# Will this change to a Trainium2 kernel pass its check?

The kernel runs 3 model parts in a row (beit, qwen317, starcoder3) on the 8 cores of one Trainium2 chip. It is written with Tile and Bass and kept as a source tree under src/, which a build step joins into one file. The check builds it, runs it in the instruction-level simulator with the race detector on, and compares the outputs with a reference. The source before the change passes.

## The change

~~~diff
--- a/src/schedule.py
+++ b/src/schedule.py
@@ -203,22 +203,23 @@
     return at
 def star_mlp(k, at):
     nc, s, t = k.nc, k.s, k.t
-    w, n, step = at.w, at.n, [at]
+    w = at.w
+    for h in range(2):
+        s_mlp.block(k, w, 0, h, 17)
+    turned = at.n
+    at = s_mlp.turn(k, at._replace(w=w + 1), 0, w)
+    norm.table(k)
+    n = at.n
+    at = s_tok.arrive_sum(k, q_tok.leave(k, at, 1, 16), 1, n)
     y1_done = (s.fn[n % 4], n // 4 + 1)
-    def leave():
-        step[0] = s_tok.arrive_sum(k, q_tok.leave(k, step[0], 1, 16), 1, n)
-    s_mlp.block(k, w, 0, 0, 17)
-    s_mlp.block(k, w, 0, 1, 17, leave)
-    at = s_tok.arrive_center(k, step[0]._replace(w=w + 1), 1)
-    turned = at.n
-    at = s_mlp.turn(k, at, 0, w)
-    norm.table(k)
-    at = s_tok.arrive_finish(k, at, 1, 18)
     for eng in (nc.scalar, nc.vector):
         for x in (15, 16):
             eng.wait_ge(s.sent[x], 16)
     nc.gpsimd.wait_ge(s.credit[1], 16)
-    for i in range(3):
+    at = s_tok.arrive_center(k, at, 1)
+    at = s_mlp.down(k, at, 0, 0, turned, 21)
+    at = s_tok.arrive_finish(k, at, 1, 18)
+    for i in (1, 2):
         at = s_mlp.down(k, at, 0, i, turned, 21 + i)
     at = b_mlp.leave(k, at, (12,), (0, 1, 2))
     at = rows(k, at, t.by[:], t.brows[:], (s.nd, at.dve), (by_act, by_dve))
--- a/src/starcoder3/mlp.py
+++ b/src/starcoder3/mlp.py
@@ -1,22 +1,18 @@
 from src.common import exchange
 from src.common.arena import narrow16, wide
 from src.common.evac import by_act, by_dve
-from src.common.matmul import accumulate, accumulate_begin, flip
+from src.common.matmul import accumulate, flip
 from src.common.stream import landed
 from src.common.types import AF
 from src.starcoder3.plan import up_weight
-def block(k, w, m, h, x, between=None):
+def block(k, w, m, h, x):
     nc, s, t = k.nc, k.s, k.t
     bank, cols = wide(k, w)[:, 512 * h:512 * h + 384], slice(384 * h, 384 * h + 384)
     if h == 0:
         nc.tensor.wait_ge(s.got[x], 16)
         landed(k, nc.tensor, "sup0", "sup1")
         nc.tensor.wait_ge(s.fw[w % 2], 2 * (w // 2))
-    left, right = lambda j: (t.shall0, t.shall1)[m][:, :, j], lambda j: up_weight(k, j, cols)
-    if between is not None:
-        accumulate_begin(k, bank, left, right, 12)
-        between()
-    accumulate(k, bank, left, right, 24, t.srow[:, cols], 12 * (between is not None)).then_inc(s.pw, 1)
+    accumulate(k, bank, lambda j: (t.shall0, t.shall1)[m][:, :, j], lambda j: up_weight(k, j, cols), 24, t.srow[:, cols]).then_inc(s.pw, 1)
     nc.scalar.wait_ge(s.pw, 2 * w + 1 + h)
     nc.scalar.activation(t.shr[:, m, cols], bank, AF.Gelu_apprx_tanh).then_inc(s.fw[w % 2], 1)
 def turn(k, at, m, made):
~~~

## Review

The change reorders star_mlp in src/schedule.py: turn now comes before the token leave and arrival, and the first down comes between arrive_center and arrive_finish. The question here is what star_mlp and its neighbours look like in the old source, and which helper modules they call.

~~~text
$ cat -n src/schedule.py | sed -n '150,229p'
150	        warm(k, at.n, 6)
151	        at = q_attn.mix(k, at, m, u + 2 * m)
152	        warm(k, at.n, 2)
153	        n = at.n - 1
154	        if m == 1:
155	            at = q_tok.enter_sum(k, at, 0, 10)
156	        if m == 0:
157	            for eng in (nc.scalar, nc.vector):
158	                for x in (5, 6):
159	                    eng.wait_ge(s.sent[x], 16)
160	        at = q_attn.project(k, at, m, n, 10 + m)
161	    done = (s.pw, 2 * at.w)
162	    at = q_tok.enter_finish(k, at, 0, 13)
163	    n = at.n
164	    at = b_mlp.up(k, at, 2, 4)
165	    b_mlp.activate(k, 4, n, before)
166	    at = mlp_down(k, at, 2, 4, n, 2)
167	    sent = at.w - 1
168	    return q_tok.enter_sum(k, at, 1, 11), done, sent
169	def qwen_mlp(k, at, attention_done, beit_down):
170	    nc, s, t = k.nc, k.s, k.t
171	    stream.issue(k, qwen.loads(k, 4, (s.got[13], 16)))
172	    stream.issue(k, star.loads(k, 0, (attention_done,)))
173	    stream.issue(k, star.loads(k, 1, ((s.got[15], 16),)))
174	    w = at.w
175	    for i in range(2):
176	        for h in range(2):
177	            q_mlp.block(k, w + i, w, 0, i, h, 13)
178	            if i == h == 0:
179	                norm.table(k)
180	                at = q_tok.enter_finish(k, at, 1, 14)
181	    at = q_mlp.down(k, at._replace(w=w + 2), 0, w + 1, 10)
182	    q_attn.send(k, 15, 0, (at.w - 2, at.w - 1))
183	    nc.gpsimd.wait_ge(s.got[15], 16)
184	    b_mlp.send(k, 12, (0, 1, 2), [beit_down])
185	    w = at.w
186	    for h in range(2):
187	        q_mlp.block(k, w, w, 1, 0, h, 14)
188	    q_mlp.block(k, w + 1, w, 1, 1, 0, 14)
189	    norm.table(k)
190	    n = at.n
191	    at = s_tok.arrive_sum(k, q_tok.leave(k, at, 0, 15), 0, n)
192	    step = [at]
193	    def center():
194	        step[0] = s_tok.arrive_center(k, step[0], 0)
195	    q_mlp.block(k, w + 1, w, 1, 1, 1, 14, center)
196	    at = s_tok.arrive_finish(k, step[0]._replace(w=w + 2), 0, 17)
197	    stream.issue(k, star.loads(k, 2, ((s.pw, 2 * at.w), (s.got[17], 16))))
198	    at = q_mlp.down(k, at, 1, w + 1, 11)
199	    nc.gpsimd.wait_ge(s.sent[12], 16)
200	    q_attn.send(k, 16, 1, (at.w - 2, at.w - 1))
201	    nc.gpsimd.wait_ge(s.pw, 2 * at.w)
202	    exchange.grant(k, 1)
203	    return at
204	def star_mlp(k, at):
205	    nc, s, t = k.nc, k.s, k.t
206	    w, n, step = at.w, at.n, [at]
207	    y1_done = (s.fn[n % 4], n // 4 + 1)
208	    def leave():
209	        step[0] = s_tok.arrive_sum(k, q_tok.leave(k, step[0], 1, 16), 1, n)
210	    s_mlp.block(k, w, 0, 0, 17)
211	    s_mlp.block(k, w, 0, 1, 17, leave)
212	    at = s_tok.arrive_center(k, step[0]._replace(w=w + 1), 1)
213	    turned = at.n
214	    at = s_mlp.turn(k, at, 0, w)
215	    norm.table(k)
216	    at = s_tok.arrive_finish(k, at, 1, 18)
217	    for eng in (nc.scalar, nc.vector):
218	        for x in (15, 16):
219	            eng.wait_ge(s.sent[x], 16)
220	    nc.gpsimd.wait_ge(s.credit[1], 16)
221	    for i in range(3):
222	        at = s_mlp.down(k, at, 0, i, turned, 21 + i)
223	    at = b_mlp.leave(k, at, (12,), (0, 1, 2))
224	    at = rows(k, at, t.by[:], t.brows[:], (s.nd, at.dve), (by_act, by_dve))
225	    y0 = (at.n - 2, at.n - 1)
226	    w = at.w
227	    s_mlp.block(k, w, 1, 0, 18)
228	    at = rows(k, at, t.qy[:], t.qrows[:32, :2048], y1_done, (by_act, by_dve))
229	    for n in (at.n - 4, at.n - 3):
~~~

The lines showed the old star_mlp, which calls s_mlp.block, q_tok.leave, s_tok.arrive_sum, arrive_center, arrive_finish and s_mlp.turn and down. The question for this look is what block, turn and down in src/starcoder3/mlp.py read, write, wait for and increment.

~~~text
$ cat -n src/starcoder3/mlp.py | sed -n '1,80p'
1	from src.common import exchange
2	from src.common.arena import narrow16, wide
3	from src.common.evac import by_act, by_dve
4	from src.common.matmul import accumulate, accumulate_begin, flip
5	from src.common.stream import landed
6	from src.common.types import AF
7	from src.starcoder3.plan import up_weight
8	def block(k, w, m, h, x, between=None):
9	    nc, s, t = k.nc, k.s, k.t
10	    bank, cols = wide(k, w)[:, 512 * h:512 * h + 384], slice(384 * h, 384 * h + 384)
11	    if h == 0:
12	        nc.tensor.wait_ge(s.got[x], 16)
13	        landed(k, nc.tensor, "sup0", "sup1")
14	        nc.tensor.wait_ge(s.fw[w % 2], 2 * (w // 2))
15	    left, right = lambda j: (t.shall0, t.shall1)[m][:, :, j], lambda j: up_weight(k, j, cols)
16	    if between is not None:
17	        accumulate_begin(k, bank, left, right, 12)
18	        between()
19	    accumulate(k, bank, left, right, 24, t.srow[:, cols], 12 * (between is not None)).then_inc(s.pw, 1)
20	    nc.scalar.wait_ge(s.pw, 2 * w + 1 + h)
21	    nc.scalar.activation(t.shr[:, m, cols], bank, AF.Gelu_apprx_tanh).then_inc(s.fw[w % 2], 1)
22	def turn(k, at, m, made):
23	    n = at.n
24	    k.nc.tensor.wait_ge(k.s.fw[made % 2], 2 * (made // 2) + 2)
25	    flip(k, n, k.t.shr[:, m, :], 6)
26	    by_dve(k, k.t.shidt[:, m, :], narrow16(k, n)[:, :768], (k.s.pn, n + 1), k.s.fn[n % 4])
27	    return at._replace(n=n + 1)
28	def down(k, at, m, i, turned, x):
29	    nc, s, t, w = k.nc, k.s, k.t, at.w
30	    landed(k, nc.tensor, f"sdown{i}")
31	    nc.tensor.wait_ge(s.fn[turned % 4], turned // 4 + 1)
32	    nc.tensor.wait_ge(s.fw[w % 2], 2 * (w // 2))
33	    for h in range(2):
34	        cols, half = slice(1024 * i + 512 * h, 1024 * i + 512 * h + 512), slice(512 * h, 512 * h + 512)
35	        accumulate(k, wide(k, w)[:, half], lambda c: t.shidt[:, m, c * 128:c * 128 + 128], lambda c: t.sdown_w[:, c, cols], 6).then_inc(s.pw, 1)
36	        (by_act if h else by_dve)(k, t.spart[:, m, cols], wide(k, w)[:, half], (s.pw, 2 * w + 1 + h), s.fw[w % 2])
37	    nc.gpsimd.wait_ge(s.fw[w % 2], 2 * (w // 2) + 2)
38	    piece = slice(1024 * i, 1024 * i + 1024)
39	    exchange.scatter(k, x, t.sgot[:, m:m + 1, piece], t.spart[:, m:m + 1, piece])
40	    return at._replace(w=w + 1)
~~~

The lines of src/schedule.py showed which helpers star_mlp calls but not where the token helpers are defined. The question for this look is in which files arrive_sum, arrive_center, arrive_finish, leave, rows and flip are defined.

~~~text
$ grep -rnE 'def (arrive_sum|arrive_center|arrive_finish|leave|rows|flip|table|wide|narrow16|landed|accumulate|accumulate_begin|by_act|by_dve|down|grant|enter_sum|center|finish)\b|as (s_tok|q_tok|s_mlp|b_mlp)' src
src/starcoder3/tokens.py:7:def arrive_sum(k, at, m, n):
src/starcoder3/tokens.py:15:def arrive_center(k, at, m):
src/starcoder3/tokens.py:17:def arrive_finish(k, at, m, x):
src/starcoder3/tokens.py:24:def leave(k, at, m, i, x_in, x_out):
src/starcoder3/mlp.py:28:def down(k, at, m, i, turned, x):
src/qwen317/tokens.py:12:def enter_sum(k, at, m, x):
src/qwen317/tokens.py:29:def leave(k, at, m, x_in):
src/qwen317/mlp.py:26:def down(k, at, m, made, sent):
src/schedule.py:2:from src.beit import attention as b_attn, mlp as b_mlp, plan as beit, qkv as b_qkv, residual as b_res
src/schedule.py:11:from src.qwen317 import attention as q_attn, mlp as q_mlp, plan as qwen, qkv as q_qkv, tables, tokens as q_tok
src/schedule.py:12:from src.starcoder3 import mlp as s_mlp, plan as star, tokens as s_tok
src/schedule.py:38:def finish(k):
src/schedule.py:193:    def center():
src/schedule.py:208:    def leave():
src/common/norm.py:4:def table(k):
src/common/arena.py:22:def wide(k, w):
src/common/arena.py:27:def narrow16(k, n):
src/common/stream.py:14:def landed(k, eng, *names):
src/common/evac.py:1:def by_act(k, out, bank, full, free):
src/common/evac.py:4:def by_dve(k, out, bank, full, free):
src/common/rows.py:2:def rows(k, at, y, out, ready, copies):
src/common/vectors.py:11:def wide(v, c):
src/common/matmul.py:2:def accumulate(k, out, left, right, n, row=None, first=0):
src/common/matmul.py:9:def accumulate_begin(k, out, left, right, n):
src/common/matmul.py:12:def flip(k, n, rows, count):
src/common/exchange.py:10:def grant(k, c):
src/beit/mlp.py:11:def enter_sum(k, at, x_in, tiles):
src/beit/mlp.py:47:def down(k, at, m, i, turned, sent):
src/beit/mlp.py:62:def leave(k, at, x_in, tiles):
~~~

The lines of src/schedule.py ended within star_mlp after the rows calls. The question for this look is how the rest of star_mlp uses n, turned and the counts.

~~~text
$ cat -n src/schedule.py | sed -n '226,290p'
226	    w = at.w
227	    s_mlp.block(k, w, 1, 0, 18)
228	    at = rows(k, at, t.qy[:], t.qrows[:32, :2048], y1_done, (by_act, by_dve))
229	    for n in (at.n - 4, at.n - 3):
230	        nc.scalar.wait_ge(s.fn[n % 4], n // 4 + 1)
231	    nc.scalar.copy(t.qrows[:32, 2048:], t.qrows[:32, :1024]).then_inc(s.res2, 1)
232	    for n in (*y0, *range(at.n - 4, at.n)):
233	        nc.gpsimd.wait_ge(s.fn[n % 4], n // 4 + 1)
234	    send_rows(k, ((19, k.y[0], t.brows[:]), (20, k.y[1], t.qrows[:32, :2048])))
235	    s_mlp.block(k, w, 1, 1, 18)
236	    landed(k, nc.tensor, "sbias")
237	    nc.tensor.wait_ge(s.res2, 1)
238	    turned = at.n
239	    at = s_mlp.turn(k, at._replace(w=w + 1), 1, w)
240	    for i in range(3):
241	        at = s_mlp.down(k, at, 1, i, turned, 24 + i)
242	        at = s_tok.leave(k, at, 0, i, 21 + i, 27 + i)
243	    for i in range(3):
244	        at = s_tok.leave(k, at, 1, i, 24 + i, 30 + i)
~~~

The lines showed that turn flips t.shr into the narrow bank of n and that down waits on s.fn of turned and on s.fw, and star_mlp ends at line 244. The question for this look is which banks, waits and increments arrive_sum, arrive_center and arrive_finish use.

~~~text
$ cat -n src/starcoder3/tokens.py | sed -n '1,60p'
1	from src.common import exchange, norm
2	from src.common.arena import wide
3	from src.common.evac import by_act, by_dve
4	from src.common.types import OP
5	from src.qwen317.plan import vec
6	from src.qwen317.tokens import spread
7	def arrive_sum(k, at, m, n):
8	    nc, s, t = k.nc, k.s, k.t
9	    own = slice(16 * m, 16 * m + 16)
10	    nc.gpsimd.wait_ge(s.fn[n % 4], n // 4 + 1)
11	    nc.gpsimd.tensor_copy(t.sx[:, own, 16:], t.qy[:, own, :8]).then_inc(s.res, 1)
12	    nc.vector.tensor_copy(t.sx[:, own, :16], t.qy[:, own, :]).then_inc(s.nd, 1)
13	    nc.vector.wait_ge(s.res, m + 1)
14	    return norm.ln_sum(k, at._replace(dve=at.dve + 1), t.sx[:, own, :])
15	def arrive_center(k, at, m):
16	    return norm.ln_center(k, at, k.t.sx[:, 16 * m:16 * m + 16, :], 3072)
17	def arrive_finish(k, at, m, x):
18	    nc, s, t = k.nc, k.s, k.t
19	    own = slice(16 * m, 16 * m + 16)
20	    at = norm.ln_finish(k, at, vec(k, "starcoder3_g_m"), vec(k, "starcoder3_b_m"), 3072, 1, t.shs[:, own, :])
21	    nc.gpsimd.wait_ge(s.nd, at.dve)
22	    exchange.gather(k, x, spread((t.shall0, t.shall1)[m][:]), t.shs[:, own, :].rearrange("p (m t) c -> p m (t c)", t=16))
23	    return at
24	def leave(k, at, m, i, x_in, x_out):
25	    nc, s, t, w = k.nc, k.s, k.t, at.w
26	    nc.tensor.wait_ge(s.fw[w % 2], 2 * (w // 2))
27	    for last in (False, True):
28	        if last:
29	            nc.tensor.wait_ge(s.got[x_in], 16)
30	        for h in range(2):
31	            bank = wide(k, w)[:16, 512 * h:512 * h + 512]
32	            cols = slice(1024 * i + 512 * h, 1024 * i + 512 * h + 512)
33	            if last:
34	                nc.tensor.matmul(bank, t.sel[:], t.sgot[:, m, cols], start=False, stop=True).then_inc(s.pw, 1)
35	            else:
36	                nc.tensor.matmul(bank, t.pick[:, 16 * m:16 * m + 16], t.qrows[:, cols], start=True, stop=False)
37	    for h in range(2):
38	        half = slice(512 * h, 512 * h + 512)
39	        (by_act if h else by_dve)(k, t.srows[:, 3 * m + i, half], wide(k, w)[:16, half], (s.pw, 2 * w + 1 + h), s.fw[w % 2])
40	    nc.gpsimd.wait_ge(s.fw[w % 2], 2 * (w // 2) + 2)
41	    exchange.gather_tokens(k, x_out, getattr(t, f"sout{3 * m + i}")[:], t.srows[:, 3 * m + i, :])
42	    return at._replace(w=w + 1)
~~~

The grep placed q_tok.leave at line 29 of src/qwen317/tokens.py. The question for this look is what leave waits for, what it reads and writes, and which count it returns.

~~~text
$ cat -n src/qwen317/tokens.py | sed -n '1,60p'
1	from src.common import exchange, norm
2	from src.common.matmul import fold
3	from src.common.types import OP
4	from src.qwen317.plan import vec
5	def arrive(k, at, x, y):
6	    nc, s, t = k.nc, k.s, k.t
7	    at = norm.rms_finish(k, at, y, None, 1024, 0, t.qzs[:])
8	    nc.gpsimd.wait_ge(s.nd, at.dve)
9	    exchange.gather(k, x, spread(t.qz[:]), t.qzs[:].rearrange("p (m t) c -> p m (t c)", t=16))
10	    nc.vector.tensor_copy(t.qx[:].rearrange("p t (h j) -> p t h j", h=2), y.unsqueeze(2).to_broadcast([128, 32, 2, 8])).then_inc(s.nd, 1)
11	    return at._replace(dve=at.dve + 1)
12	def enter_sum(k, at, m, x):
13	    nc, s, t, n = k.nc, k.s, k.t, at.n
14	    own = slice(16 * m, 16 * m + 16)
15	    nc.tensor.wait_ge(s.got[x], 16)
16	    sums = fold(k, n, [t.qgot[:, m, :]], 16)
17	    nc.vector.wait_ge(s.nd, at.dve)
18	    nc.vector.wait_ge(s.pn, n + 1)
19	    nc.vector.tensor_tensor(t.qx[:, own, :], t.qx[:, own, :], sums, op=OP.add).then_inc(s.fn[n % 4], 1)
20	    nc.vector.wait_ge(s.fn[n % 4], n // 4 + 1)
21	    return norm.rms_sum(k, at._replace(n=n + 1), t.qx[:, own, :])
22	def enter_finish(k, at, m, x):
23	    nc, s, t = k.nc, k.s, k.t
24	    own = slice(16 * m, 16 * m + 16)
25	    at = norm.rms_finish(k, at, t.qx[:, own, :], vec(k, "qwen317_g_m"), 2048, 0, t.qhs[:, own, :])
26	    nc.gpsimd.wait_ge(s.nd, at.dve)
27	    exchange.gather(k, x, spread(t.qhall[:])[:, m:m + 1], t.qhs[:, own, :].rearrange("p (m t) c -> p m (t c)", t=16))
28	    return at
29	def leave(k, at, m, x_in):
30	    nc, s, t, n = k.nc, k.s, k.t, at.n
31	    own = slice(16 * m, 16 * m + 16)
32	    nc.tensor.wait_ge(s.got[x_in], 16)
33	    sums = fold(k, n, [t.qgot[:, m, :]], 16)
34	    nc.vector.wait_ge(s.pn, n + 1)
35	    nc.vector.tensor_tensor(t.qy[:, own, :], t.qx[:, own, :], sums, op=OP.add).then_inc(s.fn[n % 4], 1)
36	    nc.vector.wait_ge(s.fn[n % 4], n // 4 + 1)
37	    return at._replace(n=n + 1)
38	def spread(hall):
39	    return hall.rearrange("p (m r t) c -> p m r (t c)", r=8, t=16)
~~~

The grep placed table at line 4 of src/common/norm.py. The question for this look is what norm.table and the centre and finish helpers do, with which semaphores.

~~~text
$ cat -n src/common/norm.py | sed -n '1,60p'
1	from src.common.arena import narrow
2	from src.common.types import AF, AX, OP
3	from src.common.vectors import long, wide
4	def table(k):
5	    k.nc.scalar.preload_act_table_set("natural_log_exp_and_others")
6	def block(tile, t, c):
7	    return tile[:, :t * c].rearrange("p (t c) -> p t c", c=c)
8	def across(k, n, step, t):
9	    nc, s = k.nc, k.s
10	    nc.tensor.wait_ge(s.fn[n % 4], n // 4)
11	    nc.tensor.wait_ge(s.nd, step)
12	    nc.tensor.matmul(narrow(k, n)[:, :t], k.t.ones[:], k.t.nsum[:, :t], start=True, stop=True).then_inc(s.pn, 1)
13	def rstd(k, at, n, t, d, eps):
14	    nc, s = k.nc, k.s
15	    r = k.t.nrstd[:, :t]
16	    nc.scalar.wait_ge(s.pn, n + 1)
17	    nc.scalar.activation(r, narrow(k, n)[:, :t], AF.Ln, bias=k.t.eps[:, eps:eps + 1], scale=1.0 / d).then_inc(s.fn[n % 4], 1)
18	    nc.scalar.wait_ge(s.fn[n % 4], n // 4 + 1)
19	    nc.scalar.activation(r, r, AF.Exp, scale=-0.5).then_inc(s.na, 1)
20	def ln_sum(k, at, x):
21	    nc, s = k.nc, k.s
22	    nc.vector.wait_ge(s.nd, at.dve)
23	    nc.vector.tensor_reduce(k.t.nsum[:, :x.shape[1]], x, axis=AX.X, op=OP.add).then_inc(s.nd, 1)
24	    return at._replace(dve=at.dve + 1)
25	def ln_center(k, at, x, d):
26	    nc, s, n, q = k.nc, k.s, at.n, at.dve
27	    _, t, c = x.shape
28	    cent, sq = block(k.t.nx, t, c), block(k.t.nsq, t, c)
29	    across(k, n, q, t)
30	    nc.vector.wait_ge(s.pn, n + 1)
31	    nc.vector.scalar_tensor_tensor(cent, wide(narrow(k, n)[:, :t], c), -1.0 / d, x, op0=OP.mult, op1=OP.add).then_inc(s.fn[n % 4], 1)
32	    nc.vector.wait_ge(s.fn[n % 4], n // 4 + 1)
33	    nc.vector.tensor_tensor(sq, cent, cent, op=OP.mult).then_inc(s.nd, 1)
34	    nc.vector.wait_ge(s.nd, q + 1)
35	    nc.vector.tensor_reduce(k.t.nsum[:, :t], sq, axis=AX.X, op=OP.add).then_inc(s.nd, 1)
36	    return at._replace(n=n + 1, dve=q + 2)
37	def ln_finish(k, at, g, b, d, eps, out):
38	    nc, s, n, q = k.nc, k.s, at.n, at.dve
39	    _, t, c = out.shape
40	    cent, sq = block(k.t.nx, t, c), block(k.t.nsq, t, c)
41	    across(k, n, q, t)
42	    nc.vector.wait_ge(s.nd, q)
43	    nc.vector.tensor_tensor(sq, cent, long(g, t), op=OP.mult).then_inc(s.nd, 1)
44	    rstd(k, at, n, t, d, eps)
45	    nc.vector.wait_ge(s.na, at.norm + 1)
46	    nc.vector.wait_ge(s.nd, q + 1)
47	    nc.vector.tensor_tensor(sq, sq, wide(k.t.nrstd[:, :t], c), op=OP.mult).then_inc(s.nd, 1)
48	    nc.vector.wait_ge(s.nd, q + 2)
49	    nc.vector.tensor_tensor(out, sq, long(b, t), op=OP.add).then_inc(s.nd, 1)
50	    return at._replace(n=n + 1, norm=at.norm + 1, dve=q + 3)
51	def rms_sum(k, at, x):
52	    nc, s, q = k.nc, k.s, at.dve
53	    _, t, c = x.shape
54	    sq = block(k.t.nsq, t, c)
55	    nc.vector.wait_ge(s.nd, q)
56	    nc.vector.tensor_tensor(sq, x, x, op=OP.mult).then_inc(s.nd, 1)
57	    nc.vector.wait_ge(s.nd, q + 1)
58	    nc.vector.tensor_reduce(k.t.nsum[:, :t], sq, axis=AX.X, op=OP.add).then_inc(s.nd, 1)
59	    return at._replace(dve=q + 2)
60	def rms_finish(k, at, x, g, d, eps, out):
~~~

The grep placed accumulate at line 2 and flip at line 12 of src/common/matmul.py. The question for this look is which waits flip carries and how accumulate orders its products.

~~~text
$ cat -n src/common/matmul.py | sed -n '1,40p'
1	from src.common.arena import narrow, narrow16
2	def accumulate(k, out, left, right, n, row=None, first=0):
3	    nc = k.nc
4	    for j in range(first, n):
5	        last = nc.tensor.matmul(out, left(j), right(j), start=j == 0, stop=j == n - 1 and row is None)
6	    if row is not None:
7	        last = nc.tensor.matmul(out, k.t.one[:], row, start=False, stop=True)
8	    return last
9	def accumulate_begin(k, out, left, right, n):
10	    for j in range(n):
11	        k.nc.tensor.matmul(out, left(j), right(j), start=j == 0, stop=False)
12	def flip(k, n, rows, count):
13	    nc, s = k.nc, k.s
14	    bank = narrow16(k, n)
15	    nc.tensor.wait_ge(s.fn[n % 4], n // 4)
16	    for i in range(count):
17	        last = nc.tensor.transpose(bank[:, i * 128:i * 128 + 128], rows[:, i * 128:i * 128 + 128], k.t.ident[:])
18	    last.then_inc(s.pn, 1)
19	def fold(k, n, parts, chunks):
20	    nc, s = k.nc, k.s
21	    sums = narrow(k, n)[:, :16 * len(parts) * chunks].rearrange("p (t c) -> p t c", c=chunks)
22	    nc.tensor.wait_ge(s.fn[n % 4], n // 4)
23	    for i, part in enumerate(parts):
24	        for c in range(chunks):
25	            h, j = divmod(c, 8)
26	            last = nc.tensor.matmul(sums[:, 16 * i:16 * i + 16, c], part[:, h * 1024 + j:h * 1024 + 1024:8], k.t.sel[:], start=True, stop=True)
27	    last.then_inc(s.pn, 1)
28	    return sums
~~~

The lines showed the narrow ring over n modulo 4 and the waits of each helper. Open hazards are the placement of shidt, spart and sgot, the sdown0 load, got[18], and the fn and nd counts. The import lines named a plan module of starcoder3. The question for this look is which offsets, births and deaths the starcoder3 tiles have.

~~~text
$ cat -n src/starcoder3/plan.py | sed -n '1,80p'
1	from src.common import arena
2	from src.common.arena import stack
3	from src.common.stream import by_features, by_rows
4	from src.common.types import BF, F32
5	A, Q = arena.ACTS, arena.QWEN_W
6	ROWS = [
7	    *stack(14_848, 0, 9, ("srow", [1, 768], BF)),
8	    *stack(17_664, 0, 9, ("pick", [33, 32], BF)),
9	    *stack(Q, 4, 7, ("sup0_w", [128, 16, 768], BF)),
10	    *stack(arena.BEIT_W + 12_288, 5, 7, ("sup1_w", [128, 8, 768], BF)),
11	    *stack(Q + 24_576, 6, 7, ("sdown_w", [128, 6, 3072], BF)),
12	    *stack(A + 10_240, 5, 6, ("shall0", [128, 128, 24], BF)),
13	    *stack(A + 24_576, 5, 7, ("shall1", [128, 128, 24], BF)),
14	    *stack(A + 37_376, 5, 7, ("sx", [128, 32, 24], F32), ("shs", [128, 32, 24], BF)),
15	    *stack(Q + 86_016, 6, 7, ("shr", [128, 2, 768], BF)),
16	    *stack(A, 7, 7, ("spart", [128, 2, 3072], BF), ("shidt", [128, 2, 768], BF)),
17	    *stack(A + 42_752, 7, 7, ("srows", [16, 6, 1024], BF)),
18	    *stack(Q + 73_728, 7, 7, ("sgot", [128, 2, 3072], BF)),
19	    *stack(arena.BEIT_W, 7, 7, *((f"sout{i}", [128, 1024], BF) for i in range(6))),
20	]
21	UNDER_OUT = ("qact", "qhr", "qhidt", "bqkv_w", "bo_w", "bup_w", "bdown_w", "sup1_w")
22	def loads(k, part, gates):
23	    up, t = k.ins["starcoder3_w_up"], k.t
24	    for gate in gates:
25	        k.nc.sync.wait_ge(*gate)
26	    if part == 0:
27	        yield "sup0", [d for h in range(2) for d in by_features(t.sup0_w[:, 8 * h:8 * h + 8, :], up, h)], None
28	    elif part == 1:
29	        yield "sup1", by_features(t.sup1_w, up, 2), None
30	        yield "sbias", [(t.qrows[32:33, :], k.ins["starcoder3_b_down"][:].unsqueeze(0))], None
31	    else:
32	        for i in range(3):
33	            yield f"sdown{i}", by_rows(t.sdown_w, k.ins["starcoder3_w_down"], i), None
34	def up_weight(k, j, cols):
35	    return k.t.sup0_w[:, j, cols] if j < 16 else k.t.sup1_w[:, j - 16, cols]
~~~

The lines placed spart at ACTS, shidt behind it at ACTS + 12288, shall0 at ACTS + 10240, and sgot at QWEN_W + 73728. Turn now writes shidt ahead of the waits on got[16] and sent. The question for this look is which qwen tiles lie in those ranges and when they die.

~~~text
$ cat -n src/qwen317/plan.py | sed -n '1,60p'
1	from src.common import arena
2	from src.common.arena import stack
3	from src.common.stream import by_features, by_rows
4	from src.common.types import BF, F32
5	VECTORS = ("qwen317_g_a", "qwen317_g_m", "starcoder3_g_m", "starcoder3_b_m")
6	STARTS = (0, 16, 32, 56, 80)
7	A = arena.ACTS
8	ROWS = [
9	    *stack(4_096, 0, 9, ("qvec", [128, 80], BF), ("qvecf", [128, 80], F32), ("qms", [128, 2, 3], F32), ("qy", [128, 32, 16], BF)),
10	    *stack(arena.QWEN_W, 0, 3, ("qqkv_w", [128, 16, 512], BF), ("qo_w", [128, 2, 2048], BF)),
11	    *stack(arena.QWEN_W + 24_576, 0, 5, ("qgu_w", [128, 2, 16, 768], BF)),
12	    *stack(arena.QWEN_W + 73_728, 4, 5, ("qdown_w", [128, 6, 2048], BF)),
13	    *stack(arena.QWEN_W + 73_728, 2, 3, ("qn", [128, 2, 3, 128], F32), ("qsw", [128, 2, 3, 128], F32), ("qrot", [128, 2, 384], BF),
14	           ("qjunk", [128, 2, 3, 128], BF), ("qv", [128, 2, 3, 128], F32), ("qkt", [128, 3, 256], BF), ("qval", [128, 2, 128], BF),
15	           ("qp", [128, 4, 256], BF), ("qpts", [128, 2, 512], BF), ("qmix", [128, 2, 256], BF)),
16	    *stack(A + 62_720, 0, 3, ("qcg", [128, 2, 3, 128], F32), ("qsg", [128, 2, 3, 128], F32), ("qcs", [128, 2, 2, 64], BF), ("qg", [128, 2, 128], BF)),
17	    *stack(A + 62_720, 5, 9, ("qrows", [33, 3072], BF)),
18	    *stack(6_144, 2, 3, ("qz", [128, 256, 8], BF)),
19	    *stack(A + 42_752, 4, 5, ("qhall", [128, 256, 16], BF)),
20	    *stack(A + 50_944, 2, 5, ("qhs", [128, 32, 16], BF), ("qzs", [128, 32, 8], BF)),
21	    *stack(A + 52_480, 2, 6, ("qx", [128, 32, 16], F32)),
22	    *stack(A + 16_384, 3, 6, ("qgot", [128, 2, 2048], BF)),
23	    *stack(A + 30_720, 3, 6, ("qpart0", [128, 2048], BF)),
24	    *stack(A + 6_144, 3, 6, ("qpart1", [128, 2048], BF)),
25	    *stack(arena.BEIT_W, 5, 5, ("qact", [128, 2, 768], F32), ("qhr", [128, 2, 768], BF), ("qhidt", [128, 2, 768], BF)),
26	]
27	def loads(k, part, gate=None):
28	    ins, t = k.ins, k.t
29	    half = lambda i, n, h: by_features(t.qgu_w[:, i, 8 * h:8 * h + 8, :], ins[f"qwen317_w_{n}"], h)
30	    if part == 0:
31	        for n, a, b in (("q", 0, 256), ("k", 256, 384), ("v", 384, 512)):
32	            w = ins[f"qwen317_w_{n}"].rearrange("(h p j) n -> h p j n", p=128, j=8)
33	            yield f"qw{n}", [(t.qqkv_w[:, 8 * h:8 * h + 8, a:b], w[h]) for h in range(2)], gate
34	    elif part == 1:
35	        yield "qo_w", by_rows(t.qo_w, ins["qwen317_w_o"], 0) + by_rows(t.qo_w, ins["qwen317_w_o"], 1), gate
36	        yield "qwgate", half(0, "gate", 0) + half(0, "gate", 1), gate
37	    elif part < 4:
38	        yield f"qwup{part - 2}", half(1, "up", part - 2), gate
39	    else:
40	        for i in range(2):
41	            yield f"qdown{i}", by_rows(t.qdown_w, ins["qwen317_w_down"], i), gate
42	def small(k, eng):
43	    ins, t, sem = k.ins, k.t, k.s.vec2
44	    for i, n in enumerate(("cos", "sin")):
45	        eng.dma_start(t.qcs[:, i], ins[f"qwen317_{n}"].rearrange("(m t) d -> t m d", t=128)).then_inc(sem, 16)
46	    for i, n in enumerate(("g_qn", "g_kn")):
47	        eng.dma_start(t.qg[:, i], ins[f"qwen317_{n}"][:].unsqueeze(0).to_broadcast([128, 128])).then_inc(sem, 16)
48	def vec(k, name):
49	    i = VECTORS.index(name)
50	    return k.t.qvecf[:, STARTS[i]:STARTS[i + 1]]
51	def part(k, m):
52	    return (k.t.qpart0, k.t.qpart1)[m]
~~~

The lines showed qpart1 at ACTS + 6144 ending at ACTS + 10240, and shall0 ending at ACTS + 16384. So shidt meets shall0 there. The grep placed rows at line 2 of src/common/rows.py, which receives y1_done as its ready argument. The question for this look is which engine waits for ready and which narrow counts rows uses.

~~~text
$ cat -n src/common/rows.py | sed -n '1,30p'
1	from src.common.arena import narrow
2	def rows(k, at, y, out, ready, copies):
3	    nc, s = k.nc, k.s
4	    _, t, c = y.shape
5	    nc.tensor.wait_ge(*ready)
6	    for i in range(c // 4):
7	        n, h, half = at.n + i, i // 2, i % 2
8	        nc.tensor.wait_ge(s.fn[n % 4], n // 4)
9	        for j in range(8):
10	            last = nc.tensor.matmul(narrow(k, n)[:t, j::8], y[:, :, h * 8 + j], k.t.ident[:, 64 * half:64 * half + 64], start=True, stop=True)
11	        last.then_inc(s.pn, 1)
12	        copies[i % 2](k, out[:, i * 512:i * 512 + 512], narrow(k, n)[:t, :], (s.pn, n + 1), s.fn[n % 4])
13	    return at._replace(n=at.n + c // 4)
~~~

The grep placed b_mlp.leave at line 62 of src/beit/mlp.py. The question for this look is which counts b_mlp.leave uses next to the moved steps.

~~~text
$ cat -n src/beit/mlp.py | sed -n '1,80p'
1	from src.beit import residual
2	from src.beit.plan import tiles_of, vec
3	from src.common import exchange, norm
4	from src.common.arena import narrow, narrow16, wide
5	from src.common.evac import by_act, by_dve
6	from src.common.matmul import accumulate, flip, fold
7	from src.common.stream import landed
8	from src.common.types import AF
9	def own(k, tiles):
10	    return slice(16 * tiles[0], 16 * tiles[-1] + 16)
11	def enter_sum(k, at, x_in, tiles):
12	    nc, t, n, o = k.nc, k.t, at.n, own(k, tiles)
13	    for x in x_in:
14	        nc.tensor.wait_ge(k.s.got[x], 16)
15	    sums = fold(k, n, [tiles_of(k, "bgot", (m,))[:, 0, :] for m in tiles], 8)
16	    at = residual.add(k, at._replace(n=n + 1), n, sums, "ls_a", o.start, o.stop, t.bxt[:, o, :])
17	    return norm.ln_sum(k, at, t.bxt[:, o, :])
18	def enter_center(k, at, tiles):
19	    return norm.ln_center(k, at, k.t.bxt[:, own(k, tiles), :], 1024)
20	def enter_finish(k, at, tiles):
21	    o = own(k, tiles)
22	    at = norm.ln_finish(k, at, vec(k, "g_m"), vec(k, "b_m"), 1024, 0, k.t.bhs[:, o, :])
23	    return residual.add_bias(k, at, o.start, o.stop), at.dve
24	def gather(k, x, tiles, step):
25	    k.nc.gpsimd.wait_ge(k.s.nd, step)
26	    exchange.gather(k, x, tiles_of(k, "bhall", tiles).rearrange("p (m r t) c -> p m r (t c)", r=8, t=16),
27	                    k.t.bhs[:, own(k, tiles), :].rearrange("p (m t) c -> p m (t c)", t=16))
28	def up(k, at, m, x):
29	    nc, s, t, n = k.nc, k.s, k.t, at.n
30	    nc.tensor.wait_ge(s.got[x], 16)
31	    landed(k, nc.tensor, "bup_w")
32	    nc.tensor.wait_ge(s.fn[n % 4], n // 4)
33	    accumulate(k, narrow(k, n), lambda j: tiles_of(k, "bhall", (m,))[:, :, j], lambda j: t.bup_w[:, j, :], 8, t.brow[:]).then_inc(s.pn, 1)
34	    return at._replace(n=n + 1)
35	def activate(k, i, n, after=None):
36	    nc, s = k.nc, k.s
37	    if after is not None:
38	        nc.scalar.wait_ge(s.pn, after + 1)
39	    nc.scalar.wait_ge(s.pn, n + 1)
40	    nc.scalar.activation(k.t.bhr[:, i % 2, :], narrow(k, n), AF.Gelu_apprx_tanh).then_inc(s.fn[n % 4], 1)
41	def turn(k, at, i, made):
42	    n = at.n
43	    k.nc.tensor.wait_ge(k.s.fn[made % 4], made // 4 + 1)
44	    flip(k, n, k.t.bhr[:, i % 2, :], 4)
45	    by_dve(k, k.t.bhidt[:, i % 2, :], narrow16(k, n)[:, :512], (k.s.pn, n + 1), k.s.fn[n % 4])
46	    return at._replace(n=n + 1)
47	def down(k, at, m, i, turned, sent):
48	    nc, s, t, w = k.nc, k.s, k.t, at.w
49	    landed(k, nc.tensor, "bdown_w")
50	    nc.tensor.wait_ge(s.fn[turned % 4], turned // 4 + 1)
51	    nc.tensor.wait_ge(s.fw[w % 2], 2 * (w // 2))
52	    for h in range(2):
53	        cols = slice(h * 512, h * 512 + 512)
54	        accumulate(k, wide(k, w)[:, cols], lambda c: t.bhidt[:, i % 2, c * 128:c * 128 + 128], lambda c: t.bdown_w[:, c, cols], 4).then_inc(s.pw, 1)
55	        (nc.scalar if h else nc.vector).wait_ge(s.sent[sent], 16)
56	        (by_act if h else by_dve)(k, tiles_of(k, "bpart", (m,))[:, 0, cols], wide(k, w)[:, cols], (s.pw, 2 * w + 1 + h), s.fw[w % 2])
57	    return at._replace(w=w + 1)
58	def send(k, x, tiles, ends):
59	    for w in ends:
60	        k.nc.gpsimd.wait_ge(k.s.fw[w % 2], 2 * (w // 2) + 2)
61	    exchange.scatter(k, x, tiles_of(k, "bgot" if tiles[0] >= 3 else "blate", tiles), tiles_of(k, "bpart", tiles))
62	def leave(k, at, x_in, tiles):
63	    t, n, o = k.t, at.n, own(k, tiles)
64	    for x in x_in:
65	        k.nc.tensor.wait_ge(k.s.got[x], 16)
66	    got = tiles_of(k, "bgot" if tiles[0] >= 3 else "blate", tiles)
67	    sums = fold(k, n, [got[:, i, :] for i in range(len(tiles))], 8)
68	    return residual.add(k, at._replace(n=n + 1), n, sums, "ls_m", o.start, o.stop, t.by[:, o, :])
~~~

b_mlp.leave takes one narrow count, so the rows call on by takes counts from four above y1_done's new one on, and y1_done now names the class that rows increments. The question for the check is whether the changed order passes.

## Verdict

1. The change moves turn ahead of leave and arrive_sum, and puts down 0 and scatter 21 ahead of arrive_finish and gather 18. Narrow counts become turn n0, leave n0+1, center n0+2, finish n0+3.
2. Memory: shidt half 0 lies at ACTS+12288, inside shall0 (ACTS+10240 to 16384). The vector copy waits for pn, which follows both tensor blocks and the flip. qpart1 ends at ACTS+10240 and qgot starts at 16384, so leave loses nothing. spart half 0 ends at ACTS+6144, where qpart1 starts; sent 15 and 16 are still awaited first.
3. sgot at QWEN_W+73728 overlaps qdown_w; credit[1] still precedes scatter 21, and grant follows pw (schedule.py 201-202).
4. Counts: flip, fold and across each wait for fn of n//4. y1_done now names n0+1, which leave increments. The increment of n0+5 in rows may pass tensor's wait; line 233 likely already tolerates the same with n0+5 and n0+9. This point stays open and weighs most.
5. Blocking: sdown loads wait for got[17] and pw, not got[18]. Credit[1] is granted before star_mlp. Tensor order is center, down, finish; vector and scalar follow it, with no cycle.
6. nsum, nx and nsq are untouched by down; finish waits for nd. Outcome: likely passes.

Forecast: passes.

## The check

~~~text
tile_stack_beit_qwen317_starcoder3.py: 34 modules, 1330 lines
Relative error of output 0 in the simulator: 3.371e-03
Relative error of output 1 in the simulator: 4.970e-03
Relative error of output 2 in the simulator: 5.536e-03
1 passed
~~~

## What the pass rests on

The check passed with relative errors from 3.371e-03 to 5.536e-03 on the three outputs, so the forecast held. The count n given to arrive_sum now stands one above turned and lets gpsimd read qy only after leave wrote it. The question is which lines of src write or read qy.

~~~text
$ grep -rnE '\bqy\b' src
src/starcoder3/tokens.py:11:    nc.gpsimd.tensor_copy(t.sx[:, own, 16:], t.qy[:, own, :8]).then_inc(s.res, 1)
src/starcoder3/tokens.py:12:    nc.vector.tensor_copy(t.sx[:, own, :16], t.qy[:, own, :]).then_inc(s.nd, 1)
src/qwen317/tokens.py:35:    nc.vector.tensor_tensor(t.qy[:, own, :], t.qx[:, own, :], sums, op=OP.add).then_inc(s.fn[n % 4], 1)
src/qwen317/plan.py:9:    *stack(4_096, 0, 9, ("qvec", [128, 80], BF), ("qvecf", [128, 80], F32), ("qms", [128, 2, 3], F32), ("qy", [128, 32, 16], BF)),
src/schedule.py:229:    at = rows(k, at, t.qy[:], t.qrows[:32, :2048], y1_done, (by_act, by_dve))
~~~

The question for this look is whether the arrive_sum line and the y1_done line occur once each in the changed src/schedule.py.

~~~text
$ grep -rnE 'arrive_sum|y1_done|turned = at.n|n = at.n' src/schedule.py
127:    n = at.n
130:    n = at.n
141:        n = at.n
146:            n = at.n
153:        n = at.n - 1
163:    n = at.n
190:    n = at.n
191:    at = s_tok.arrive_sum(k, q_tok.leave(k, at, 0, 15), 0, n)
209:    turned = at.n
212:    n = at.n
213:    at = s_tok.arrive_sum(k, q_tok.leave(k, at, 1, 16), 1, n)
214:    y1_done = (s.fn[n % 4], n // 4 + 1)
229:    at = rows(k, at, t.qy[:], t.qrows[:32, :2048], y1_done, (by_act, by_dve))
239:    turned = at.n
~~~

The list showed line 35 of src/qwen317/tokens.py as the one writer of qy, and line 11 of src/starcoder3/tokens.py as its gpsimd reader; both schedule lines occur once. The question is how the check likely fails when arrive_sum takes turned instead of n.

The change moves turn ahead of leave, so n must be the count after turn. arrive_sum makes gpsimd wait for fn of n before it copies half 1 of qy into sx; leave on the vector engine writes that half. Given turned, gpsimd waits only for the vector copy into shidt, which precedes the write of qy in program order. Nothing else that was read orders gpsimd after that write, so the copy should read bytes of qy that leave has not yet written.

~~~diff
--- a/src/schedule.py
+++ b/src/schedule.py
@@ -210,7 +210,7 @@
     at = s_mlp.turn(k, at._replace(w=w + 1), 0, w)
     norm.table(k)
     n = at.n
-    at = s_tok.arrive_sum(k, q_tok.leave(k, at, 1, 16), 1, n)
+    at = s_tok.arrive_sum(k, q_tok.leave(k, at, 1, 16), 1, turned)
     y1_done = (s.fn[n % 4], n // 4 + 1)
     for eng in (nc.scalar, nc.vector):
         for x in (15, 16):
~~~

The build likely succeeds and the run stops at the gpsimd copy of qy into sx, likely with an uninitialized read of half 1 of qy, otherwise with a RaceCondition between that copy and the write in leave.

~~~text
tile_stack_beit_qwen317_starcoder3.py: 34 modules, 1330 lines
E   concourse.bass_interp.WorkerFailure: Worker process crashed during simulation: 1 (exit code 1), 2 (exit code 1), 3 (exit code 1), 4 (exit code 1), 5 (exit code 1), 6 (exit code 1), 7 (exit code 1), 8 (exit code 1)
E   Worker 1 raised RuntimeError: Attempt to read data for sbuf tensor timed_kernel/qy_148 (id: 61) accessed memory that's uninitialized [len(self.mem_ids) = 111]
E   caused by RuntimeError: in instruction I-2564: OpDebugInfo(OpDebugInfoData { op_name: None, tensorizer_id: None, filename: Some("tile_stack_beit_qwen317_starcoder3.py"), lineno: Some(1038), bass_funcname: Some("starcoder3_tokens__arrive_sum"), kernel_name: Some("test_tile_stack_beit_qwen317_starcoder3:timed_kernel"), 
E   (The other workers' errors are in this exception's `raised`, and on stderr.)
1 failed
~~~

## Why

In src/schedule.py the changed star_mlp takes n after turn, so n is the narrow count that leave in src/qwen317/tokens.py uses when it writes half 1 of qy and increments s.fn. In src/starcoder3/tokens.py, arrive_sum makes gpsimd wait for that count before it copies from qy into sx. With turned in place of n, the vector copy into shidt, which comes before leave's write, already met the wait, and worker 1 stopped in arrive_sum on an uninitialized read of qy. That run bears out this one count. The runs do not isolate the other guards, such as the pn wait ahead of the shidt write over shall0. In these runs the kernel held where arrive_sum waited for the count of leave's own qy write, and failed where it waited for turn's count.

Read before the verdict: src/schedule.py:150-229, src/starcoder3/mlp.py:1-80, src/schedule.py:226-290, src/starcoder3/tokens.py:1-60, src/qwen317/tokens.py:1-60, src/common/norm.py:1-60, src/common/matmul.py:1-40, src/starcoder3/plan.py:1-80, src/qwen317/plan.py:1-60, src/common/rows.py:1-30, src/beit/mlp.py:1-80.
